# Will this change to a Trainium2 kernel pass its check?

The kernel runs 3 model parts in a row (mamba780, stable3, mt5d) on the 8 cores of one Trainium2 chip. It is written with Tile and Bass and kept as a source tree under src/, which a build step joins into one file. The check builds it, runs it in the instruction-level simulator with the race detector on, and compares the outputs with a reference. The source before the change passes.

## The change

~~~diff
--- /dev/null
+++ b/src/common/clock.py
@@ -0,0 +1,10 @@
+from src.common.arena import BF16
+COLUMNS = 256
+def warm(g, bank, count):
+    k, out = g.consts, g.arena.bank(bank)[:, :COLUMNS]
+    for _ in range(count):
+        g.nc.tensor.matmul(out, k.ident[:], k.ones32[:].bitcast(BF16), start=True, stop=True)
+    if count:
+        g.pe.up(g.nc.tensor.matmul(out, k.ident[:], k.ones32[:].bitcast(BF16), start=True, stop=True))
+        g.finished(k.ident, k.ones32, g.arena.pairs[bank // 2])
+
--- a/src/mamba780/finish.py
+++ b/src/mamba780/finish.py
@@ -2,10 +2,10 @@
 from src.common.arena import F32
 from src.mamba780 import config as c
 Act, Alu, Axis = mybir.ActivationFunctionType, mybir.AluOpType, mybir.AxisListType
-def finish(g, p):
+def finish(g, p, at):
     nc, k, pe, act, dve = g.nc, g.consts, g.pe, g.act, g.dve
     ps = g.arena.bank(0)[:, :c.OUT]
-    sq = dve.up(nc.vector.tensor_reduce(p.sq[:], p.every[:, :, c.OUT:].bitcast(F32).rearrange("p r c -> p (r c)"), Axis.X, Alu.add))
+    sq = at.arrived = dve.up(nc.vector.tensor_reduce(p.sq[:], p.every[:, :, c.OUT:].bitcast(F32).rearrange("p r c -> p (r c)"), Axis.X, Alu.add))
     nc.scalar.wait_ge(dve.sem, sq)
     log = act.up(nc.scalar.activation(p.sq_log[:], p.sq[:], Act.Ln, scale=1.0 / c.INNER, bias=k.eps5[:]))
     nc.scalar.wait_ge(act.sem, log)
--- a/src/mamba780/gate.py
+++ b/src/mamba780/gate.py
@@ -4,7 +4,7 @@
 def gate(g, p, at):
     nc, pe, act, dve = g.nc, g.pe, g.act, g.dve
     shape = [128, c.TILES, 128]
-    ps = g.arena.bank(5)[:, :c.OWN].rearrange("p (m t) -> p m t", m=c.TILES)
+    ps = g.arena.bank(3)[:, :c.OWN].rearrange("p (m t) -> p m t", m=c.TILES)
     nc.tensor.wait_ge(*at.w_z)
     for m in range(c.TILES):
         for kt in range(c.KT):
@@ -18,5 +18,5 @@
     sg = dve.up(nc.vector.scalar_tensor_tensor(p.sg[:], p.gate_tanh[:], 1.0, p.gate[:], Alu.add, Alu.mult))
     nc.vector.wait_ge(dve.sem, max(sg, at.vectors))
     at.sg = dve.up(nc.vector.tensor_tensor(p.sgo[:], p.sg[:], p.g_o.unsqueeze(2).to_broadcast(shape), Alu.mult))
-    g.finished(p.w_z, p.xt, p.gate, p.gate_tanh, p.sg, p.sgo, g.vectors.columns, p.rb, g.arena.pairs[2])
+    g.finished(p.w_z, p.xt, p.gate, p.gate_tanh, p.sg, p.sgo, g.vectors.columns, p.rb, g.arena.pairs[1])
 
--- a/src/mamba780/load.py
+++ b/src/mamba780/load.py
@@ -21,7 +21,7 @@
 def weights(g, p, ins, at, pid):
     u = ins["mamba780_w_u"].rearrange("(p k) c -> p k c", k=c.KT)
     at.w_pair = g.stream.load(p.w_pair, p.w_pair[:], u[:, :, c.INNER:])
+    at.w_z = g.stream.load(p.w_z, p.w_z[:], ins["mamba780_w_z"].rearrange("(p k) c -> p k c", k=c.KT))
     at.w_val = g.stream.load(p.w_val, p.w_val[:], u[:, :, bass.ds(pid * c.OWN, c.OWN)])
-    at.w_z = g.stream.load(p.w_z, p.w_z[:], ins["mamba780_w_z"].rearrange("(p k) c -> p k c", k=c.KT))
     at.w_o = g.stream.load(p.w_o, p.w_o[:], ins["mamba780_w_o"].rearrange("(j p) c -> p j c", p=128))
 
--- a/src/schedule.py
+++ b/src/schedule.py
@@ -2,6 +2,7 @@
 from concourse import mybir
 import concourse.bass as bass
 from src.common import consts
+from src.common.clock import warm
 from src.common.tables import EXP_TANH, LOG_EXP, switch
 from src.mamba780 import conv, decay, finish, gate, links, mix
 from src.mamba780 import load as m_load
@@ -28,48 +29,56 @@
         m_load.weights(g, m, ins, at, at.pid)
         at.rows = g.stream.vectors("rows", nc.sync, g.vectors.loads)
         g.stream.vectors("s_vectors", nc.sync, s_load.vectors(s, ins))
-        s_load.cache(g, s.k, ins["stable3_k_past"])
-        s_load.projections(g, s, ins)
+        s_load.cache(g, s.k[:3], ins["stable3_k_past"])
         switch(g, LOG_EXP)
         at.ready = consts.build(g)
         at.cleared = links.clear(g, m)
         masks.masks(g, s, at)
+        nc.tensor.wait_ge(g.pool.sem, at.ready["ones32"])
+        warm(g, 5, 14)
         conv.diagonals(g, m, at, range(3, 5), at.early, 7)
         m_norm.norm(g, m, at)
         decay.steps(g, m, at)
         switch(g, EXP_TANH)
         conv.diagonals(g, m, at, range(0, 3), at.late, 6)
         at.pair = conv.conv(g, m, at, m.w_pair, at.w_pair, (3, 2), (4, 5))
+        at.vectors = g.vectors.turn(g, at.rows, 2)
+        decay.fade(g, m, at)
+        gate.gate(g, m, at)
+        links.links(g, m, at)
         conv.skips(g, m, at)
-        decay.fade(g, m, at)
-        links.links(g, m, at)
         at.val = conv.conv(g, m, at, m.w_val, at.w_val, (0, 3), (6, 7))
         links.weighted(g, m, at)
-        at.vectors = g.vectors.turn(g, at.rows, 2)
-        gate.gate(g, m, at)
         mix.mix(g, m, at)
         mix.parts(g, m, at)
         switch(g, LOG_EXP)
     x.deal(m.every[:].bitcast(INT32), m.mine[:].bitcast(INT32), "R p S c -> S p R c")
     with g.section("turn a"):
-        turns.turn("ADADADADAD")
+        turns.turn("ADADAD", 0)
     with g.section("mamba out"):
-        finish.finish(g, m)
+        finish.finish(g, m, at)
+        nc.sync.wait_ge(g.dve.sem, at.arrived)
+        s_load.cache(g, s.k[:4], ins["stable3_k_past"], 3)
     x.gather(m.y0[:], m.y[:], "R p c -> S p R c")
     nc.gpsimd.dma_start(out=by_core(outs[0][:, :]), in_=m.y0[:])
     with g.section("turn b"):
-        turns.turn("ADADADADAD")
+        turns.turn("ADADAD", 2)
 def stable(g, m, s, t, at, x, ins, outs, turns):
     nc = g.nc
     with g.section("attention"):
         own = s_load.residual(g, s, m.y0, nc.gpsimd.partition_id())
         s_norm.stats(g, s, at, m.y0)
-        turns.turn("DA")
+        nc.sync.wait_ge(g.dve.sem, at.arrived)
+        s_load.cache(g, s.k, ins["stable3_k_past"], 4)
+        s_load.projections(g, s, ins)
+        turns.turn("DA", 2)
         s_norm.norm(g, s, at, m.y0)
-        turns.turn("ADA")
-        project.project(g, s, at, range(0, 2))
-        turns.turn("DADAD")
-        project.project(g, s, at, range(2, 5))
+        turns.turn("ADADADAD", 2)
+        project.project(g, s, at, range(0, 1))
+        turns.turn("DADA", 0)
+        project.project(g, s, at, range(1, 3))
+        turns.turn("DADA", 0)
+        project.project(g, s, at, range(3, 5))
         v_loads = s_load.cache(g, s.v[:5], ins["stable3_v_past"])
         nc.sync.wait_ge(g.pe.sem, at.h_read)
         s_load.head_weights(g, s, ins, at.pid)
@@ -77,13 +86,25 @@
         nc.sync.wait_ge(g.dve.sem, at.h)
         v_loads += s_load.cache(g, s.v, ins["stable3_v_past"], 5)
         values.clear(g, s, at)
-        project.keep_values(g, s, at)
-        project.turn(g, s, at)
+        project.turn(g, s, at, 0)
         queries.queries(g, s, at)
+        project.turn(g, s, at, 1)
+        project.product(g, s, at)
         softmax.new_scores(g, s, at)
+        scored = []
         for n in range(sc.THIRDS):
+            if n == 2:
+                scores.rows(g, s, at, 0, scored[0])
             scores.scores(g, s, at, turns, n)
-            softmax.softmax(g, s, at, n)
+            scored.append(at.scored)
+        softmax.powers(g, s, at, 0)
+        scores.rows(g, s, at, 1, scored[1])
+        softmax.weights(g, s, at, 0)
+        softmax.powers(g, s, at, 1)
+        scores.rows(g, s, at, 2, scored[2])
+        softmax.weights(g, s, at, 1)
+        softmax.powers(g, s, at, 2)
+        softmax.weights(g, s, at, 2)
         for n in range(sc.THIRDS):
             values.values(g, s, at, v_loads, n)
         values.new_weights(g, s, at)
@@ -117,9 +138,6 @@
         own_attention.scores(g, t, at)
         own_attention.mix(g, t, at)
     x.gather(every1, t.mix[:], "R p t -> S p R t")
-    with g.section("rest out"):
-        out.out(g, s, s.y_rest, s.x_rest, s.wo_rest, 2, sc.REST_OUT)
-    x.gather(t.rests[:], s.y_rest[:], "R p c -> S p R c")
     with g.section("cross attention"):
         halves = add_out.add_out(g, t, at, t.every1, t.wo, t.x, t.x1)
         t_norm.norm(g, t, at, t.x1, 1, halves)
@@ -134,6 +152,9 @@
         cross_attention.softmax(g, t, at)
         cross_attention.mix(g, t, at)
     x.gather(every2, t.cmix[:], "R p t -> S p R t")
+    with g.section("rest out"):
+        out.out(g, s, s.y_rest, s.x_rest, s.wo_rest, 2, sc.REST_OUT)
+    x.gather(t.rests[:], s.y_rest[:], "R p c -> S p R c")
     with g.section("forward"):
         halves = add_out.add_out(g, t, at, t.every2, t.wco, t.x1, t.x2)
         for half in halves:
@@ -154,7 +175,7 @@
     x.gather(t.last[:], t.y[:], "R p c -> S p R c")
     nc.sync.dma_start(out=by_core(outs[2][:, :]), in_=t.last[:])
 def run(g, m, s, t, x, ins, outs):
-    at = SimpleNamespace(pb={}, st={}, diag={})
+    at = SimpleNamespace(pb={}, st={}, diag={}, powers={})
     m.g_o = g.vectors.add(ins["mamba780_g_o"])
     t.gains = [g.vectors.add(ins["mt5d_" + name]) for name in ("g_a", "g_c", "g_m")]
     turns = keys.Keys(g, s)
--- a/src/stable3/keys.py
+++ b/src/stable3/keys.py
@@ -1,9 +1,10 @@
 from src.common.arena import BF16
+from src.common.clock import warm
 from src.stable3 import config as c
 class Keys:
     def __init__(self, g, p):
         self.g, self.p, self.count, self.free, self.turned, self.open = g, p, 0, [None, None], {}, None
-    def turn(self, engines):
+    def turn(self, engines, warm_bank=None):
         g = self.g
         nc, pe, act, dve = g.nc, g.pe, g.act, g.dve
         if self.open is not g.open:
@@ -19,6 +20,8 @@
             for i in range(8):
                 last = nc.tensor.transpose(ps[:, 128 * i:128 * i + 128], flat[:, 128 * i:128 * i + 128], g.consts.ident[:])
             done = pe.up(last)
+            if warm_bank is not None:
+                warm(g, warm_bank, 2)
             count, engine, copy = (act, nc.scalar, nc.scalar.copy) if letter == "A" else (dve, nc.vector, nc.vector.tensor_copy)
             engine.wait_ge(pe.sem, done)
             self.free[side] = self.turned[letter] = count.sem, count.up(copy(flat, ps))
--- a/src/stable3/norm.py
+++ b/src/stable3/norm.py
@@ -7,7 +7,7 @@
     x = y0[:].rearrange("p r c -> p (r c)")
     at.sin = pool.up(nc.gpsimd.tensor_scalar(p.turn[:, 1, :c.ROT], p.turn[:, 1, :c.ROT], -1.0, None, Alu.mult))
     at.gain = pool.up(nc.gpsimd.tensor_copy(p.gain[:], p.gb[:]))
-    sums = dve.up(nc.vector.tensor_reduce(p.sums[:], x.rearrange("p (i c) -> p i c", i=3), Axis.X, Alu.add))
+    sums = at.arrived = dve.up(nc.vector.tensor_reduce(p.sums[:], x.rearrange("p (i c) -> p i c", i=3), Axis.X, Alu.add))
     nc.vector.wait_ge(dve.sem, sums)
     mean = dve.up(nc.vector.scalar_tensor_tensor(p.sums[:], p.sums[:], 1.0, p.weights[:], Alu.mult, Alu.mult, accum_out=p.mean[:]))
     nc.scalar.wait_ge(dve.sem, mean)
@@ -29,7 +29,7 @@
     nc.tensor.wait_ge(dve.sem, at.h)
     nc.vector.wait_ge(pool.sem, at.gain)
     nc.scalar.wait_ge(pool.sem, at.gain)
-    for bank, tiles in ((0, range(0, 7)), (1, range(7, 13)), (5, range(13, c.KT))):
+    for bank, tiles in ((0, range(0, 6)), (1, range(6, 14)), (5, range(14, c.KT))):
         ps = g.arena.bank(bank, BF16)
         for i, kt in enumerate(tiles):
             turned = nc.tensor.transpose(ps[:, 128 * i:128 * i + 128], p.h[:, kt::c.KT], k.ident[:])
--- a/src/stable3/plan.py
+++ b/src/stable3/plan.py
@@ -17,8 +17,8 @@
             ("gb", [128, 2, c.KT], BF16), ("gain", [128, 2, c.KT], F32), ("turn", [c.B, 2, 2 * c.ROT], BF16),
             ("sums", [128, 3], F32), ("weights", [128, 3], F32), ("mean", [128, 1], F32), ("sq", [128, 2], F32), ("var", [128, 1], F32),
             ("log", [128, 1], F32), ("rstd", [128, 1], F32),
-            ("ht", [128, c.KT, c.B], BF16), ("qk", [c.B, 2, c.HEADS, c.HEAD], F32), ("swap", [c.B, 2, c.HEADS, 2, c.ROT], F32),
-            ("q", [c.B, c.OWN], BF16), ("v_new", [c.B, c.OWN], BF16), ("s_new", [c.B, c.HEADS], F32),
+            ("ht", [128, c.KT, c.B], BF16), ("qk", [c.B, 2, c.OWN], BF16), ("straight", [c.B, 2, c.HEADS, 2 * c.ROT], F32), ("swap", [c.B, 2, c.HEADS, 2, c.ROT], F32),
+            ("v_new", [c.B, c.OWN], BF16), ("s_new", [c.B, c.HEADS], F32),
             ("qt", [c.HEAD, c.B, c.HEADS], BF16), ("shift", [c.HEAD, 320], BF16),
             ("new", [128, c.THIRDS], F32), ("top", [128, c.THIRDS], F32), ("shift_by", [128, c.THIRDS], F32), ("total", [128, c.THIRDS], F32),
             ("p_new", [128, c.THIRDS], F32), ("inverse", [128, c.THIRDS], F32),
--- a/src/stable3/project.py
+++ b/src/stable3/project.py
@@ -13,35 +13,33 @@
                                     start=kt == 0, stop=kt == c.KT - 1)
     at.qkv = pe.up(last)
     g.finished(p.ht, *p.w[groups.start:groups.stop], *g.arena.pairs[1:3])
-def keep_values(g, p, at):
-    nc, pe, act = g.nc, g.pe, g.act
+def turn(g, p, at, i):
+    nc, pe, act, dve = g.nc, g.pe, g.act, g.dve
+    ps = g.arena.bank(2 + i)[:c.B, :c.OWN].rearrange("p (h e) -> p h e", h=c.HEADS)
+    out = p.qk[:, i].rearrange("p (h e) -> p h e", h=c.HEADS)
+    nc.vector.wait_ge(pe.sem, at.qkv)
+    nc.vector.wait_ge(g.pool.sem, at.sin)
+    shape = [c.B, c.HEADS, 2 * c.ROT]
+    dve.up(nc.vector.tensor_tensor(p.straight[:, i], ps[:, :, :2 * c.ROT], p.turn[:, 0, :].unsqueeze(1).to_broadcast(shape), Alu.mult))
+    for s in range(2):
+        sin = p.turn[:, 1, c.ROT * s:c.ROT * (s + 1)].unsqueeze(1).to_broadcast([c.B, c.HEADS, c.ROT])
+        crossed = dve.up(nc.vector.tensor_tensor(p.swap[:, i, :, s, :], ps[:, :, c.ROT * (1 - s):c.ROT * (2 - s)], sin, Alu.mult))
+    plain = dve.up(nc.vector.tensor_copy(out[:, :, 2 * c.ROT:], ps[:, :, 2 * c.ROT:]))
+    nc.vector.wait_ge(dve.sem, crossed)
+    at.turned = dve.up(nc.vector.tensor_tensor(out[:, :, :2 * c.ROT], p.straight[:, i], p.swap[:, i].rearrange("p h s r -> p h (s r)"), Alu.add))
+    g.finished(p.qk, p.turn, p.straight, p.swap, g.arena.pairs[1])
+def product(g, p, at):
+    nc, pe, act, dve = g.nc, g.pe, g.act, g.dve
     nc.scalar.wait_ge(pe.sem, at.qkv)
     act.up(nc.scalar.copy(p.v_new[:], g.arena.bank(4)[:c.B, :c.OWN]))
-    g.finished(p.v_new, g.arena.pairs[2])
-def turn(g, p, at):
-    nc, pe, act, dve = g.nc, g.pe, g.act, g.dve
-    both = g.arena.pairs[1][:c.B].rearrange("p (s x) -> p s x", s=2)[:, :, :c.OWN].rearrange("p s (h e) -> p s h e", h=c.HEADS)
-    nc.vector.wait_ge(pe.sem, at.qkv)
-    shape = [c.B, 2, c.HEADS, 2 * c.ROT]
-    straight = dve.up(nc.vector.tensor_tensor(p.qk[:, :, :, :2 * c.ROT], both[:, :, :, :2 * c.ROT], p.turn[:, 0, :].unsqueeze(1).unsqueeze(1).to_broadcast(shape), Alu.mult))
-    nc.vector.wait_ge(g.pool.sem, at.sin)
-    for s in range(2):
-        other = both[:, :, :, c.ROT * (1 - s):c.ROT * (2 - s)]
-        sin = p.turn[:, 1, c.ROT * s:c.ROT * (s + 1)].unsqueeze(1).unsqueeze(1).to_broadcast([c.B, 2, c.HEADS, c.ROT])
-        crossed = dve.up(nc.vector.tensor_tensor(p.swap[:, :, :, s, :], other, sin, Alu.mult))
-    plain = dve.up(nc.vector.tensor_copy(p.qk[:, :, :, 2 * c.ROT:], both[:, :, :, 2 * c.ROT:]))
-    nc.vector.wait_ge(dve.sem, crossed)
-    turned = p.qk[:, :, :, :2 * c.ROT]
-    added = dve.up(nc.vector.tensor_tensor(turned, turned, p.swap[:].rearrange("p i h s r -> p i h (s r)"), Alu.add))
-    nc.vector.wait_ge(dve.sem, added)
-    at.q = dve.up(nc.vector.tensor_copy(p.q[:], p.qk[:, 0].rearrange("p h e -> p (h e)")))
-    product = dve.up(nc.vector.tensor_tensor(p.product[:], p.qk[:, 0], p.qk[:, 1], Alu.mult))
-    nc.vector.wait_ge(dve.sem, product)
+    nc.vector.wait_ge(dve.sem, at.turned)
+    both = dve.up(nc.vector.tensor_tensor(p.product[:].rearrange("p h e -> p (h e)"), p.qk[:, 0], p.qk[:, 1], Alu.mult))
+    nc.vector.wait_ge(dve.sem, both)
     summed = dve.up(nc.vector.tensor_reduce(p.s_new[:], p.product[:], Axis.X, Alu.add))
     nc.vector.wait_ge(dve.sem, summed)
     shape = [c.B, 2, 16, 2]
     new = p.s_new[:].rearrange("p (a l) -> p a l", a=2).unsqueeze(2).to_broadcast(shape)
     for q in range(2):
         at.s_spread = dve.up(nc.vector.tensor_tensor(p.s_spread[:, q], p.by_seq[:, q].unsqueeze(1).unsqueeze(3).to_broadcast(shape), new, Alu.mult))
-    g.finished(p.qk, p.turn, p.swap, p.q, p.product, p.s_new, p.s_spread, p.by_seq, g.arena.pairs[1])
+    g.finished(p.v_new, p.qk, p.product, p.s_new, p.s_spread, p.by_seq, g.arena.pairs[2])
 
--- a/src/stable3/queries.py
+++ b/src/stable3/queries.py
@@ -3,9 +3,9 @@
 def queries(g, p, at):
     nc, k, pe, act, dve = g.nc, g.consts, g.pe, g.act, g.dve
     ps = g.arena.bank(5, BF16)[:c.HEAD, :c.HEADS * c.B]
-    nc.tensor.wait_ge(dve.sem, at.q)
+    nc.tensor.wait_ge(dve.sem, at.turned)
     for h in range(c.HEADS):
-        last = nc.tensor.transpose(ps[:, c.B * h:c.B * h + c.B], p.q[:, c.HEAD * h:c.HEAD * h + c.HEAD], k.ident[:c.B, :c.B])
+        last = nc.tensor.transpose(ps[:, c.B * h:c.B * h + c.B], p.qk[:, 0, c.HEAD * h:c.HEAD * h + c.HEAD], k.ident[:c.B, :c.B])
     done = pe.up(last)
     nc.vector.wait_ge(pe.sem, done)
     qt = dve.up(nc.vector.tensor_copy(p.qt[:], ps.rearrange("p (h b) -> p b h", h=c.HEADS)))
@@ -21,5 +21,5 @@
         engine.wait_ge(pe.sem, done)
         free[side] = count.sem, count.up(copy(p.qb[:, i].rearrange("p m x -> p (m x)"), out))
     at.qb = free
-    g.finished(p.q, p.qt, p.shift, p.qb, k.ident, g.arena.pairs[0], g.arena.pairs[2])
+    g.finished(p.qk, p.qt, p.shift, p.qb, k.ident, g.arena.pairs[0], g.arena.pairs[2])
 
--- a/src/stable3/scores.py
+++ b/src/stable3/scores.py
@@ -17,10 +17,14 @@
                                     start=(i % 8, j) == (0, 0), stop=(i % 8, j) == (7, 4), skip_group_check=True)
             done += count
     at.scored = pe.up(last)
-    nc.vector.wait_ge(pe.sem, at.scored)
+    g.finished(p.qb, *p.k[2 * n:2 * n + 2], banks)
+def rows(g, p, at, n, scored):
+    nc, pe, dve = g.nc, g.pe, g.dve
+    banks = g.arena.pairs[(1, 0, 1)[n]]
+    nc.vector.wait_ge(pe.sem, scored)
     for quarter in range(4):
         quad = slice(32 * quarter, 32 * quarter + 32)
         src = banks[quad, :].rearrange("p (i s x l) -> p x s i l", s=c.LOW, x=4, l=2)[:, quarter]
         at.st[n] = dve.up(nc.vector.transpose(p.st[quad, n, :], src))
-    g.finished(p.qb, p.st, *p.k[2 * n:2 * n + 2], banks)
+    g.finished(p.st, banks)
 
--- a/src/stable3/softmax.py
+++ b/src/stable3/softmax.py
@@ -11,8 +11,8 @@
     nc.scalar.wait_ge(pe.sem, done)
     at.new = act.up(nc.scalar.copy(p.new[:], ps))
     g.finished(p.s_spread, p.third, p.new, p.by_side, p.mask, g.arena.pairs[0])
-def softmax(g, p, at, n):
-    nc, act, dve, pool = g.nc, g.act, g.dve, g.pool
+def powers(g, p, at, n):
+    nc, act, dve = g.nc, g.act, g.dve
     one = slice(n, n + 1)
     nc.vector.wait_ge(dve.sem, max(at.st[n], at.mask))
     nc.vector.wait_ge(act.sem, at.new)
@@ -22,8 +22,12 @@
     shift = dve.up(nc.vector.tensor_scalar(p.shift_by[:, one], p.top[:, one], -c.SCALE, None, Alu.mult))
     nc.scalar.wait_ge(dve.sem, shift)
     act.up(nc.scalar.activation(p.e[:, n, :], p.st[:, n, :], Act.Exp, bias=p.shift_by[:, one], scale=c.SCALE, accum_out=p.total[:, one]))
-    powers = act.up(nc.scalar.activation(p.p_new[:, one], p.new[:, one], Act.Exp, bias=p.shift_by[:, one], scale=c.SCALE))
-    nc.vector.wait_ge(act.sem, powers)
+    at.powers[n] = act.up(nc.scalar.activation(p.p_new[:, one], p.new[:, one], Act.Exp, bias=p.shift_by[:, one], scale=c.SCALE))
+    g.finished(p.top, p.st, p.mask, p.shift_by, p.e, p.total, p.p_new, p.new)
+def weights(g, p, at, n):
+    nc, act, dve, pool = g.nc, g.act, g.dve, g.pool
+    one = slice(n, n + 1)
+    nc.vector.wait_ge(act.sem, at.powers[n])
     total = dve.up(nc.vector.tensor_tensor(p.total[:, one], p.total[:, one], p.p_new[:, one], Alu.add))
     nc.vector.wait_ge(dve.sem, total)
     inverse = dve.up(nc.vector.reciprocal(p.inverse[:, one], p.total[:, one]))
@@ -35,5 +39,5 @@
     for quarter in range(4):
         quad = slice(32 * quarter, 32 * quarter + 32)
         at.pb[n] = dve.up(nc.vector.transpose(p.pb[quad, n, :, :, 2 * quarter:2 * quarter + 2], p.p[quad, n, :].rearrange("p (s x) -> p s x", s=c.LOW)))
-    g.finished(p.top, p.st, p.mask, p.shift_by, p.e, p.total, p.p_new, p.inverse, p.p, p.pb, p.new)
+    g.finished(p.e, p.total, p.p_new, p.inverse, p.p, p.pb)
 
~~~

## Review

The change reorders loads, moves PSUM banks and adds warm matmuls. It shows the old order: all keys load in mamba, and turns run ten, ten and ten. How does src/common/section.py make engines and finished tiles ordered inside and between sections?

~~~text
$ cat -n src/common/section.py | sed -n '1,33p'
1	class Count:
2	    def __init__(self, tc, name):
3	        self.sem, self.n = tc.alloc_semaphore(name), 0
4	    def up(self, instruction):
5	        instruction.then_inc(self.sem, 1)
6	        self.n += 1
7	        return self.n
8	class Program:
9	    def __init__(self, tc, arena, consts, vectors, stream):
10	        self.tc, self.nc, self.arena, self.consts, self.vectors, self.stream = tc, tc.nc, arena, consts, vectors, stream
11	        self.pe, self.act, self.dve, self.pool = (Count(tc, n) for n in ("pe", "act", "dve", "pool"))
12	        self.open = None
13	    def section(self, name):
14	        return Section(self, name)
15	    def finished(self, *tensors):
16	        for count in (self.pe, self.act, self.dve, self.pool):
17	            if count.n:
18	                self.open.done.setdefault((count.sem, count.n), []).extend(t[:] for t in tensors)
19	class Section:
20	    def __init__(self, program, name):
21	        self.program, self.done = program, {}
22	        self.guard = program.tc.tile_critical(name=name, done=self.done)
23	    def __enter__(self):
24	        p = self.program
25	        for count in (p.pe, p.act, p.dve, p.pool):
26	            count.n = 0
27	        p.open = self
28	        p.stream.enter(self.done)
29	        self.guard.__enter__()
30	        return self
31	    def __exit__(self, *error):
32	        self.program.open = None
33	        return self.guard.__exit__(*error)
~~~

The change does not say how a load waits for its destination. How does src/common/stream.py issue loads and count their semaphores?

~~~text
$ cat -n src/common/stream.py | sed -n '1,24p'
1	DEPTH = 8
2	class Stream:
3	    def __init__(self, tc):
4	        self.tc, self.nc = tc, tc.nc
5	        self.ring = [tc.alloc_semaphore(f"load{i}") for i in range(DEPTH)]
6	        self.counts, self.issued, self.done = [0] * DEPTH, 0, None
7	    def enter(self, done):
8	        self.counts, self.done = [0] * DEPTH, done
9	    def load(self, tensor, out, source):
10	        slot = self.issued % DEPTH
11	        sem = self.ring[slot]
12	        if self.counts[slot]:
13	            self.nc.sync.wait_ge(sem, self.counts[slot])
14	        self.nc.sync.dma_start(out=out, in_=source).then_inc(sem, 16)
15	        self.issued += 1
16	        self.counts[slot] += 16
17	        self.done[(sem, self.counts[slot])] = [tensor[:]]
18	        return sem, self.counts[slot]
19	    def vectors(self, name, engine, loads, *sources):
20	        sem, count = self.tc.alloc_semaphore(name), 16 * len(loads)
21	        for _, out, source in loads:
22	            engine.dma_start(out=out, in_=source).then_inc(sem, 16)
23	        self.done[(sem, count)] = [t[:] for t in {id(t): t for t in [*sources, *(t for t, _, _ in loads)]}.values()]
24	        return sem, count
~~~

The lines of stream.py showed a ring of eight load semaphores waited on by sync. Which sizes does src/stable3/config.py give?

~~~text
$ cat -n src/stable3/config.py | sed -n '1,26p'
1	B = 96
2	PAIRS = B // 2
3	D = 2560
4	INNER, REPEAT = 1536, 1024
5	KT = D // 128
6	GROUP = 4
7	HEADS = 4
8	HEAD = 80
9	ROT = 10
10	LOW = 8
11	ROW = HEAD * LOW
12	OWN = HEADS * HEAD
13	EPS = 1e-6
14	SCALE = 0.111803399
15	HEAD_OUT, MID_OUT, TAIL_OUT = 96, 96, 128
16	REST_OUT = MID_OUT + TAIL_OUT
17	THIRDS, IN_THIRD = 3, 16
18	SPAN = 32 * LOW
19	HIDE = -1e30
20	IN_TILE = 8
21	IN_LOAD = 4
22	TURNS = IN_TILE * ROW // 1024
23	CUTS = []
24	for _j in range(5):
25	    _first, _last = 128 * _j // HEAD, (128 * _j + 127) // HEAD
26	    CUTS.append((_first, [128 * _j - HEAD * s for s in range(_first, _last + 1)]))
~~~

The change slices loads by s.k[:3], s.k[:4] and a fourth argument. How does src/stable3/load.py issue the cache, projections and later loads, and what are the arguments?

~~~text
$ grep -rnE . src/stable3/load.py
1:import concourse.bass as bass
2:from src.stable3 import config as c
3:def vectors(p, ins):
4:    def get(name):
5:        return ins["stable3_" + name]
6:    loads = [(p.gb, p.gb[:, i, :], get(name).rearrange("(p k) -> p k", k=c.KT)) for i, name in enumerate(("g_a", "b_a"))]
7:    for i, name in enumerate(("cos", "sin")):
8:        for s in range(2):
9:            loads.append((p.turn, p.turn[:, i, c.ROT * s:c.ROT * (s + 1)], get(name)[0:1, :].to_broadcast([c.B, c.ROT])))
10:    return loads
11:def projections(g, p, ins):
12:    for i, tile in enumerate(p.w):
13:        for j, name in enumerate(("w_q", "w_k", "w_v")):
14:            rows = ins["stable3_" + name].rearrange("(p k) c -> p k c", k=c.KT)[:, c.GROUP * i:c.GROUP * (i + 1), :]
15:            g.stream.load(tile, tile[:, j], rows)
16:def cache(g, tiles, source, start=0):
17:    tickets = []
18:    for first in range(c.IN_TILE * start, c.IN_TILE * len(tiles), c.IN_LOAD):
19:        tile, at = tiles[first // c.IN_TILE][:].rearrange("p (m x) -> p m x", x=c.ROW), first % c.IN_TILE
20:        rows = source[2 * first:2 * (first + c.IN_LOAD)].rearrange("(m q) h (hi lo) e -> (q h hi) m (lo e)", q=2, lo=c.LOW)
21:        tickets.append(g.stream.load(tiles[first // c.IN_TILE], tile[:, at:at + c.IN_LOAD, :], rows))
22:    return tickets
23:def head_weights(g, p, ins, pid):
24:    rows = ins["stable3_w_o"].rearrange("(k p) c -> p k c", p=c.HEAD)
25:    g.stream.load(p.wo_head, p.wo_head[:], rows[:, :, bass.ds(pid * c.HEAD_OUT, c.HEAD_OUT)])
26:def rest_weights(g, p, ins, pid):
27:    rows = ins["stable3_w_o"].rearrange("(k p) c -> p k c", p=c.HEAD)
28:    g.stream.load(p.wo_rest, p.wo_rest[:, :, :c.MID_OUT], rows[:, :, bass.ds(pid * c.MID_OUT + 768, c.MID_OUT)])
29:    g.stream.load(p.wo_rest, p.wo_rest[:, :, c.MID_OUT:], rows[:, :, bass.ds(pid * c.TAIL_OUT + c.INNER, c.TAIL_OUT)])
30:def residual(g, p, y0, pid):
31:    flat = y0[32:].rearrange("p r c -> p (r c)")
32:    return g.stream.vectors("s_own", g.nc.gpsimd, [
33:        (p.x_head, p.x_head[:], flat[:, bass.ds(pid * c.HEAD_OUT, c.HEAD_OUT)]),
34:        (p.x_rest, p.x_rest[:, :c.MID_OUT], flat[:, bass.ds(pid * c.MID_OUT + 768, c.MID_OUT)]),
35:        (p.x_rest, p.x_rest[:, c.MID_OUT:], flat[:, bass.ds(pid * c.TAIL_OUT, c.TAIL_OUT)]),
36:    ], y0)
~~~

The change shows turns.turn called with letters, and keys.py only in part. How does src/stable3/keys.py count tiles, choose banks, wait for free copies and finish the keys?

~~~text
$ grep -rnE . src/stable3/keys.py
1:from src.common.arena import BF16
2:from src.stable3 import config as c
3:class Keys:
4:    def __init__(self, g, p):
5:        self.g, self.p, self.count, self.free, self.turned, self.open = g, p, 0, [None, None], {}, None
6:    def turn(self, engines):
7:        g = self.g
8:        nc, pe, act, dve = g.nc, g.pe, g.act, g.dve
9:        if self.open is not g.open:
10:            self.open, self.free, self.turned = g.open, [None, None], {}
11:        start = self.count // c.TURNS
12:        for letter in engines:
13:            tile, at = self.p.k[self.count // c.TURNS], self.count % c.TURNS
14:            flat = tile[:, 1024 * at:1024 * at + 1024]
15:            side = self.count % 2
16:            ps = g.arena.bank(6 + side, BF16)
17:            if self.free[side]:
18:                nc.tensor.wait_ge(*self.free[side])
19:            for i in range(8):
20:                last = nc.tensor.transpose(ps[:, 128 * i:128 * i + 128], flat[:, 128 * i:128 * i + 128], g.consts.ident[:])
21:            done = pe.up(last)
22:            count, engine, copy = (act, nc.scalar, nc.scalar.copy) if letter == "A" else (dve, nc.vector, nc.vector.tensor_copy)
23:            engine.wait_ge(pe.sem, done)
24:            self.free[side] = self.turned[letter] = count.sem, count.up(copy(flat, ps))
25:            self.count += 1
26:        g.finished(g.consts.ident, g.arena.pairs[3], *self.p.k[start:-(-self.count // c.TURNS)])
~~~

Keys.turn waits for nothing that its key tile's load sets when that load is started in its own section, and stream.load returns tickets. The change loads s.k from tile 4 and w in the attention section that uses them: hazard one. Where do the docs treat tile_critical?

~~~text
$ grep -rnE 'tile_critical|manual_schedule' docs
(library or docs, not printed)
~~~

The last printed lines of keys.py show the turn's own waits, on self.free and pe alone. Which waits stand in src/stable3/project.py before its matmuls read p.w and p.ht, and which bank does each group use?

~~~text
$ cat -n src/stable3/project.py | sed -n '1,46p'
1	from concourse import mybir
2	from src.stable3 import config as c
3	Act, Alu, Axis = mybir.ActivationFunctionType, mybir.AluOpType, mybir.AxisListType
4	def project(g, p, at, groups):
5	    nc, pe, act, dve = g.nc, g.pe, g.act, g.dve
6	    if 0 in groups:
7	        nc.tensor.wait_ge(dve.sem, at.ht_dve)
8	        nc.tensor.wait_ge(act.sem, at.ht_act)
9	    for kt in range(c.GROUP * groups.start, c.GROUP * groups.stop):
10	        tile = p.w[kt // c.GROUP]
11	        for i in range(3):
12	            last = nc.tensor.matmul(g.arena.bank(2 + i)[:c.B, :c.OWN], p.ht[:, kt, :], tile[:, i, kt % c.GROUP, :],
13	                                    start=kt == 0, stop=kt == c.KT - 1)
14	    at.qkv = pe.up(last)
15	    g.finished(p.ht, *p.w[groups.start:groups.stop], *g.arena.pairs[1:3])
16	def keep_values(g, p, at):
17	    nc, pe, act = g.nc, g.pe, g.act
18	    nc.scalar.wait_ge(pe.sem, at.qkv)
19	    act.up(nc.scalar.copy(p.v_new[:], g.arena.bank(4)[:c.B, :c.OWN]))
20	    g.finished(p.v_new, g.arena.pairs[2])
21	def turn(g, p, at):
22	    nc, pe, act, dve = g.nc, g.pe, g.act, g.dve
23	    both = g.arena.pairs[1][:c.B].rearrange("p (s x) -> p s x", s=2)[:, :, :c.OWN].rearrange("p s (h e) -> p s h e", h=c.HEADS)
24	    nc.vector.wait_ge(pe.sem, at.qkv)
25	    shape = [c.B, 2, c.HEADS, 2 * c.ROT]
26	    straight = dve.up(nc.vector.tensor_tensor(p.qk[:, :, :, :2 * c.ROT], both[:, :, :, :2 * c.ROT], p.turn[:, 0, :].unsqueeze(1).unsqueeze(1).to_broadcast(shape), Alu.mult))
27	    nc.vector.wait_ge(g.pool.sem, at.sin)
28	    for s in range(2):
29	        other = both[:, :, :, c.ROT * (1 - s):c.ROT * (2 - s)]
30	        sin = p.turn[:, 1, c.ROT * s:c.ROT * (s + 1)].unsqueeze(1).unsqueeze(1).to_broadcast([c.B, 2, c.HEADS, c.ROT])
31	        crossed = dve.up(nc.vector.tensor_tensor(p.swap[:, :, :, s, :], other, sin, Alu.mult))
32	    plain = dve.up(nc.vector.tensor_copy(p.qk[:, :, :, 2 * c.ROT:], both[:, :, :, 2 * c.ROT:]))
33	    nc.vector.wait_ge(dve.sem, crossed)
34	    turned = p.qk[:, :, :, :2 * c.ROT]
35	    added = dve.up(nc.vector.tensor_tensor(turned, turned, p.swap[:].rearrange("p i h s r -> p i h (s r)"), Alu.add))
36	    nc.vector.wait_ge(dve.sem, added)
37	    at.q = dve.up(nc.vector.tensor_copy(p.q[:], p.qk[:, 0].rearrange("p h e -> p (h e)")))
38	    product = dve.up(nc.vector.tensor_tensor(p.product[:], p.qk[:, 0], p.qk[:, 1], Alu.mult))
39	    nc.vector.wait_ge(dve.sem, product)
40	    summed = dve.up(nc.vector.tensor_reduce(p.s_new[:], p.product[:], Axis.X, Alu.add))
41	    nc.vector.wait_ge(dve.sem, summed)
42	    shape = [c.B, 2, 16, 2]
43	    new = p.s_new[:].rearrange("p (a l) -> p a l", a=2).unsqueeze(2).to_broadcast(shape)
44	    for q in range(2):
45	        at.s_spread = dve.up(nc.vector.tensor_tensor(p.s_spread[:, q], p.by_seq[:, q].unsqueeze(1).unsqueeze(3).to_broadcast(shape), new, Alu.mult))
46	    g.finished(p.qk, p.turn, p.swap, p.q, p.product, p.s_new, p.s_spread, p.by_seq, g.arena.pairs[1])
~~~

Docs lines listed pointed to 02-tile.md for critical sections; the printed project.py itself waits only on ht before reading p.w. Does a section wait for a load that its own body starts?

~~~text
$ cat -n docs/trainium-docs/programming-models/02-tile.md | sed -n '104,182p'
(library or docs, not printed)
~~~

Lines 118 and 169 of 02-tile.md showed that Tile adds no waits between the instructions of a section body and that their order is left to the kernel. The change places fade, vectors.turn, gate and links between conv and skips. Which banks, ticks and waits does src/mamba780/links.py use, and does the moved links keep its orders?

~~~text
$ cat -n src/mamba780/links.py | sed -n '1,35p'
1	from concourse import mybir
2	from src.common.arena import BF16
3	from src.mamba780 import config as c
4	Alu = mybir.AluOpType
5	def clear(g, p):
6	    nc, pool = g.nc, g.pool
7	    pool.up(nc.gpsimd.memset(p.wide[:, :, 0:3], 0.0))
8	    cleared = pool.up(nc.gpsimd.memset(p.vd[:], 0.0))
9	    g.finished(p.wide, p.vd)
10	    return cleared
11	def links(g, p, at):
12	    nc, k, pe, act, dve = g.nc, g.consts, g.pe, g.act, g.dve
13	    ps = g.arena.bank(2)[:, :128]
14	    nc.tensor.wait_ge(dve.sem, at.pair)
15	    done = pe.up(nc.tensor.matmul(ps, p.ut[:, 3, :], p.ut[:, 4, :], start=True, stop=True))
16	    nc.vector.wait_ge(pe.sem, done)
17	    gm = dve.up(nc.vector.tensor_tensor(p.gm[:], ps, k.upto32[:], Alu.mult))
18	    nc.vector.wait_ge(dve.sem, gm)
19	    nc.vector.wait_ge(act.sem, at.fade)
20	    at.link = dve.up(nc.vector.tensor_tensor(p.link[:], p.fade[:], p.gm[:].unsqueeze(1).to_broadcast([128, c.HEADS, 128]), Alu.mult))
21	    g.finished(p.ut, p.gm, p.fade, p.link, k.upto32, g.arena.pairs[1])
22	def weighted(g, p, at):
23	    nc, k, pe, dve, pool = g.nc, g.consts, g.pe, g.dve, g.pool
24	    ps = g.arena.bank(3, BF16)[:, :c.OWN]
25	    nc.tensor.wait_ge(dve.sem, at.val)
26	    for m in range(c.TILES):
27	        last = nc.tensor.transpose(ps[:, 128 * m:128 * m + 128], p.ut[:, m, :], k.ident[:])
28	    done = pe.up(last)
29	    nc.vector.wait_ge(pe.sem, done)
30	    nc.vector.wait_ge(pool.sem, at.cleared)
31	    for e in range(2):
32	        at.vd = dve.up(nc.vector.tensor_tensor(
33	            p.vd[:, e::2, 64 * e:64 * e + 64], ps.rearrange("p (j e c) -> p j e c", e=2, c=64)[:, :, e, :],
34	            p.dt[:, e::2].unsqueeze(2).to_broadcast([128, c.TILES, 64]), Alu.mult))
35	    g.finished(p.ut, p.vd, p.dt, k.ident, g.arena.pairs[1])
~~~

The gate lines in the change wait for at.vectors and read rb, and vectors.turn uses a bank passed as two. What does src/common/vectors.py wait for and write in bank 2?

~~~text
$ cat -n src/common/vectors.py | sed -n '1,22p'
1	from src.common.arena import BF16, F32
2	ROWS = 64
3	class Vectors:
4	    def __init__(self, region):
5	        self.rows = region.take("vector_rows", [ROWS, 128], BF16)
6	        self.columns = region.take("vector_columns", [128, ROWS], F32)
7	        self.used, self.loads = 0, []
8	    def add(self, source):
9	        n = source.shape[0] // 128
10	        first, self.used = self.used, self.used + n
11	        assert self.used <= ROWS
12	        self.loads.append((self.rows, self.rows[first:first + n, :], source.rearrange("(k p) -> k p", p=128)))
13	        return self.columns[:, first:first + n]
14	    def turn(self, g, ticket, bank):
15	        nc, pe, dve = g.nc, g.pe, g.dve
16	        ps = g.arena.bank(bank, BF16)[:, :ROWS]
17	        nc.tensor.wait_ge(*ticket)
18	        done = pe.up(nc.tensor.transpose(ps[:, :self.used], self.rows[:self.used, :], g.consts.ident[:self.used, :self.used]))
19	        nc.vector.wait_ge(pe.sem, done)
20	        ready = dve.up(nc.vector.tensor_copy(self.columns[:, :self.used], ps[:, :self.used]))
21	        g.finished(self.rows, self.columns, g.consts.ident, g.arena.pairs[bank // 2])
22	        return ready
~~~

Vectors.turn reads bank 2 on vector, and links writes bank 2 on tensor after waiting only for at.pair: hazard two. Does src/mamba780/gate.py give tensor a later wait on vector, and who reads its bank, moved from 5 to 3?

~~~text
$ cat -n src/mamba780/gate.py | sed -n '1,21p'
1	from concourse import mybir
2	from src.mamba780 import config as c
3	Act, Alu = mybir.ActivationFunctionType, mybir.AluOpType
4	def gate(g, p, at):
5	    nc, pe, act, dve = g.nc, g.pe, g.act, g.dve
6	    shape = [128, c.TILES, 128]
7	    ps = g.arena.bank(5)[:, :c.OWN].rearrange("p (m t) -> p m t", m=c.TILES)
8	    nc.tensor.wait_ge(*at.w_z)
9	    for m in range(c.TILES):
10	        for kt in range(c.KT):
11	            last = nc.tensor.matmul(ps[:, m, :], p.w_z[:, kt, 128 * m:128 * m + 128], p.xt[:, kt, :], start=kt == 0, stop=kt == c.KT - 1)
12	    done = pe.up(last)
13	    nc.vector.wait_ge(pe.sem, done)
14	    half = dve.up(nc.vector.scalar_tensor_tensor(p.gate[:], ps, 0.5, p.rb[:].unsqueeze(1).to_broadcast(shape), Alu.mult, Alu.mult))
15	    nc.scalar.wait_ge(dve.sem, half)
16	    tanh = act.up(nc.scalar.activation(p.gate_tanh[:], p.gate[:], Act.Tanh))
17	    nc.vector.wait_ge(act.sem, tanh)
18	    sg = dve.up(nc.vector.scalar_tensor_tensor(p.sg[:], p.gate_tanh[:], 1.0, p.gate[:], Alu.add, Alu.mult))
19	    nc.vector.wait_ge(dve.sem, max(sg, at.vectors))
20	    at.sg = dve.up(nc.vector.tensor_tensor(p.sgo[:], p.sg[:], p.g_o.unsqueeze(2).to_broadcast(shape), Alu.mult))
21	    g.finished(p.w_z, p.xt, p.gate, p.gate_tanh, p.sg, p.sgo, g.vectors.columns, p.rb, g.arena.pairs[2])
~~~

The links, vectors and gate lines leave one other place between vectors.turn and links in the new order, the fade. Does decay.fade in src/mamba780/decay.py make tensor wait for the vector copy of bank 2?

~~~text
$ cat -n src/mamba780/decay.py | sed -n '1,36p'
1	from concourse import mybir
2	from src.mamba780 import config as c
3	Act, Alu = mybir.ActivationFunctionType, mybir.AluOpType
4	def steps(g, p, at):
5	    nc, k, pe, act, dve = g.nc, g.consts, g.pe, g.act, g.dve
6	    ps = g.arena.bank(3)[:, :c.HEADS]
7	    nc.tensor.wait_ge(dve.sem, at.xt)
8	    for kt in range(c.KT):
9	        last = nc.tensor.matmul(ps, p.xt[:, kt, :], p.w_dt[:, kt, :], start=kt == 0, stop=kt == c.KT - 1)
10	    done = pe.up(last)
11	    nc.vector.wait_ge(pe.sem, done)
12	    z = at.z = dve.up(nc.vector.scalar_tensor_tensor(p.z[:], ps, p.rstd[:], p.dt_bias[:], Alu.mult, Alu.add))
13	    nc.scalar.wait_ge(dve.sem, z)
14	    size = act.up(nc.scalar.activation(p.z_abs[:], p.z[:], Act.Abs))
15	    nc.scalar.wait_ge(act.sem, size)
16	    power = act.up(nc.scalar.activation(p.z_exp[:], p.z_abs[:], Act.Exp, scale=-1.0))
17	    nc.scalar.wait_ge(act.sem, power)
18	    act.up(nc.scalar.activation(p.z_log[:], p.z_exp[:], Act.Ln, bias=1.0))
19	    ea = act.up(nc.scalar.activation(p.ea[:], p.a_log[:], Act.Exp))
20	    nc.vector.wait_ge(act.sem, ea)
21	    dt = at.dt = dve.up(nc.vector.scalar_tensor_tensor(p.dt[:], p.z[:], 0.0, p.z_log[:], Alu.max, Alu.add))
22	    nc.vector.wait_ge(dve.sem, dt)
23	    adt = dve.up(nc.vector.scalar_tensor_tensor(p.adt[:], p.dt[:], -1.0, p.ea[:], Alu.mult, Alu.mult))
24	    nc.vector.wait_ge(dve.sem, adt)
25	    shape = [128, c.HEADS, 128]
26	    at.adt_up = dve.up(nc.vector.tensor_tensor(p.adt_up[:], k.upto32[:].unsqueeze(1).to_broadcast(shape), p.adt[:].unsqueeze(2).to_broadcast(shape), Alu.mult))
27	    g.finished(p.xt, p.w_dt, p.z, p.z_abs, p.z_exp, p.z_log, p.dt, p.ea, p.adt, p.adt_up, p.rstd, p.dt_bias, p.a_log, k.upto32, g.arena.pairs[1])
28	def fade(g, p, at):
29	    nc, k, pe, act, dve = g.nc, g.consts, g.pe, g.act, g.dve
30	    nc.tensor.wait_ge(dve.sem, at.adt_up)
31	    for bank, first, n in ((0, 0, 4), (1, 4, 2)):
32	        ps = g.arena.bank(bank)[:, :128 * n]
33	        done = pe.up(nc.tensor.matmul(ps, k.after32[:], p.adt_up[:, first:first + n, :].rearrange("p h t -> p (h t)"), start=True, stop=True))
34	        nc.scalar.wait_ge(pe.sem, done)
35	        at.fade = act.up(nc.scalar.activation(p.fade[:, first:first + n, :].rearrange("p h t -> p (h t)"), ps, Act.Exp))
36	    g.finished(p.adt_up, p.fade, k.after32, g.arena.pairs[0])
~~~

Lines 28 to 36 of decay.py and 8 to 12 of gate.py give tensor no wait on the copy of vectors.py line 20, so hazard two stays open. Hazards one and two should fire by the lines read. What does the run of the changed kernel report?

## Verdict

1. The change loads key tiles 4 and 5 and every w tile inside the attention section, delays key tile 3, warms PE, and moves gate, fade, vectors.turn and links ahead of skips.
2. Before, those loads ran in the mamba section ahead of "turn a", and Tile ordered later sections' uses of those tiles behind the ring semaphores that stream.py line 17 lists. 02-tile.md lines 118 and 169 leave order inside one body to the kernel.
3. Now turns 12 to 29 run in attention, with five turns to a tile, so turn 20 (after 6 + 6 + 2 + 6) reads tile 4. keys.py lines 17 to 20 and project.py lines 6 to 12 wait for none of the loads that the attention body starts. The tickets that load.py line 22 returns for key tiles 4 and 5 are dropped. PE reads k[4], k[5] and w unordered with their DMAs. This weighs most.
4. vectors.py line 20 reads bank 2 on DVE; links.py line 15 then writes bank 2 on PE after waiting only for at.pair, an earlier DVE count. decay.py line 30 and gate.py line 8 add no wait on the copy. This is a second unordered pair, in the section ahead of "turn a".
5. Closed: tile 3 loads in an earlier section than its turn. Bank 3 is closed too: weighted waits at.val, behind gate's DVE read.
6. Open: the later PSUM order of scores.rows, the moved rest out, and whether slow loads give an unwritten read instead; a data race is likelier.

Forecast: data race.

## The check

~~~text
tile_stack_mamba780_stable3_mt5d.py: 43 modules, 1515 lines
E   concourse.bass_interp.WorkerRaceCondition: Worker process crashed during simulation: 1 (exit code 1), 2 (exit code 1), 3 (exit code 1), 4 (exit code 1), 5 (exit code 1), 6 (exit code 1), 7 (exit code 1), 8 (exit code 1)
E   Worker 1 raised bass_rust.PsumBankConflict: PSUM bank conflict (core 0): PE WRITE(pair1) and the earlier DVE READ(pair1) both use PSUM bank 2, partitions 0-31, and nothing orders them: the earlier instruction is DVE instruction #28 and engine PE is only synchronized with DVE instructions through #27. Two engines may not access one 2048-byte PSUM bank within the same 32-partition quadrant at the same time, reads included and whether or not their bytes overlap (here partitions 0-127 on DVE and 0-127 on PE): the bank is one single-ported RAM per partition and the hardware does not arbitrate. On trn2 the NEFF runs to completion and NRT reports TRAINIUM_NC_ERROR_TYPE_PSUM_COLLISION (NRT_EXEC_COMPLETED_WITH_ERR, code 1004), a colliding read can return corrupted data and a colliding Activation or DVE write is mostly dropped; measured for every pairing of a PE write, an Activation read or write and a DVE read or write in one block, clean across quadrants and across banks. Order the two with a semaphore wait, or put them on different banks. (neuron-cc's scheduler fences such pairs, in a p
E   Prior Instruction I-506 : DVE TensorCopy wait:S[pe]>=10 out=[dt.float32@timed_kernel/vector_columns_103_set:[[64, 128], [1, 21]]] in=[dt.bfloat16@pair1_set:[[2048, 128], [1, 21]]]  update:S[dve]++1 layer=timed_kernel
E   Current Instruction I-560 :  PE Matmult wait:S[dve]>=27 out=[dt.float32@pair1_set:[[1024, 128], [1, 128]]] in=[dt.bfloat16@timed_kernel/m_ut_137_set+512:[[640, 128], [1, 128]], dt.bfloat16@timed_kernel/m_ut_137_set+384:[[640, 128], [1, 128]]] start_tensor_calc=True stop_tensor_calc=True tile_size=(128, 128) tile_position=(0, 0)  update:S[pe]++1 layer=timed_kernel
E   Prior READ AP: PhysicalAccessPattern(ap=[[2048, 128], [1, 21]], offset=0, dtype=dt.bfloat16, dynamic_ap_info=None, memref='pair1', memsetref='pair1_set', shape_register=None, bass_ap=None)
E   Current WRITE AP: PhysicalAccessPattern(ap=[[1024, 128], [1, 128]], offset=0, dtype=dt.float32, dynamic_ap_info=None, memref='pair1', memsetref='pair1_set', shape_register=None, bass_ap=None)
E   Prior Instruction Traceback:
E     File "test_sim_stack_mamba780_stable3_mt5d.py", line 1161, in test_tile_stack_mamba780_stable3_mt5d
E       _rtest()
E     File "test_sim_stack_mamba780_stable3_mt5d.py", line 867, in test_tile_stack_mamba780_stable3_mt5d
E       _ret = tile_stack_mamba780_stable3_mt5d_kernel(tc, ins, outs)
E     File "src/main.py:33, in tile_stack_mamba780_stable3_mt5d_kernel
E       schedule__run(g, m, s, t, common_exchange__Exchange(cc), ins, outs)
E     File "src/schedule.py:182, in schedule__run
E       schedule__mamba(g, m, s, at, x, ins, outs, turns)
E     File "src/schedule.py:45, in schedule__mamba
E       at.vectors = g.vectors.turn(g, at.rows, 2)
E     File "src/common/vectors.py:20, in turn
E       ready = dve.up(nc.vector.tensor_copy(self.columns[:, :self.used], ps[:, :self.used]))
E   Current Instruction Traceback:
E     File "test_sim_stack_mamba780_stable3_mt5d.py", line 1161, in test_tile_stack_mamba780_stable3_mt5d
E       _rtest()
E     File "test_sim_stack_mamba780_stable3_mt5d.py", line 867, in test_tile_stack_mamba780_stable3_mt5d
E       _ret = tile_stack_mamba780_stable3_mt5d_kernel(tc, ins, outs)
E     File "src/main.py:33, in tile_stack_mamba780_stable3_mt5d_kernel
E       schedule__run(g, m, s, t, common_exchange__Exchange(cc), ins, outs)
E     File "src/schedule.py:182, in schedule__run
E       schedule__mamba(g, m, s, at, x, ins, outs, turns)
E     File "src/schedule.py:48, in schedule__mamba
E       mamba780_links__links(g, m, at)
E     File "src/mamba780/links.py:15, in mamba780_links__links
E       done = pe.up(nc.tensor.matmul(ps, p.ut[:, 3, :], p.ut[:, 4, :], start=True, stop=True))
E   (The other workers' errors are in this exception's `raised`, and on stderr.)
1 failed
~~~

## Finding the cause

The output shows links line 15 on PE writing bank 2 after a wait for 27 of DVE, while the copy is DVE 28: hazard two fired. The moved rest out is still open. Which tiles does src/mt5d/plan.py take from the keys, values and spare regions?

~~~text
$ cat -n src/mt5d/plan.py | sed -n '1,34p'
1	from src.common.arena import BF16, F32
2	from src.mt5d import config as c
3	class Plan:
4	    def __init__(self, r, spare):
5	        def take(region, name, shape, dtype):
6	            setattr(self, name, region.take("t_" + name, shape, dtype))
7	        keys, values = r.keys.again(), r.values.again()
8	        for name, shape in (
9	            ("wq", [128, c.KT, c.QK]), ("wk", [128, c.KT, c.QK]), ("wv", [128, c.KT, c.OWN]), ("wo", [c.OWN, 8, c.D]),
10	            ("mem", [128, c.MT, c.D]), ("wck", [128, c.KT, c.QK]), ("wcv", [128, c.KT, c.OWN]), ("wcq", [128, c.KT, c.QK]),
11	            ("wco", [c.OWN, 8, c.D]), ("wg", [128, c.KT, c.HID]), ("wu", [128, c.KT, c.HID]), ("wd", [128, c.HT, c.D]),
12	            ("x", [c.T, 8, c.OWN]), ("every1", [c.OWN, 8 * c.T]), ("every2", [c.OWN, 8 * c.T]),
13	            ("every3", [c.T, 8, c.OWN]), ("last", [c.T, 8, c.OWN]), ("rests", [c.T, 8, 224]),
14	        ):
15	            take(keys, name, shape, BF16)
16	        for name, shape in (
17	            ("qt", [128, 2, c.T]),
18	            ("v", [c.T, 2, c.OWN]),
19	            ("cv", [128, c.MT, 2, c.OWN]),
20	            ("hide", [c.T, 2, c.T]),
21	        ):
22	            take(spare, name, shape, BF16)
23	        for name, shape, dtype in (
24	            ("junk", [c.T, c.D], BF16), ("ssq", [c.T, 1], F32), ("log", [c.T, 1], F32), ("rstd", [c.T, 1], F32), ("rdiag", [c.T, c.T], F32),
25	            ("rb", [128, c.T], F32), ("xt", [128, c.KT, c.T], BF16), ("kt", [128, c.T], BF16),
26	            ("top", [c.T, 2], F32), ("tops", [c.T, 4], F32), ("bias", [c.T, 2], F32), ("total", [c.T, 2], F32), ("totals", [c.T, 4], F32), ("inverse", [c.T, 2], F32),
27	            ("e", [c.T, 2, c.T], BF16), ("p", [c.T, 2, c.T], BF16), ("pt", [c.T, 2 * c.T], BF16), ("mix", [c.OWN, c.T], BF16),
28	            ("mt", [128, c.KT, c.MEM], BF16), ("ckt", [128, c.MEM], BF16), ("ce", [c.T, 2, c.MEM], BF16), ("cp", [c.T, 2, c.MEM], BF16),
29	            ("cpt", [128, 2, c.MT * c.T], BF16), ("cmix", [c.OWN, c.T], BF16),
30	            ("x1", [c.T, c.D], BF16), ("x2", [c.T, c.D], BF16), ("x2_own", [c.T, c.OWN], BF16),
31	            ("gate", [128, c.HT, c.T], F32), ("act", [128, c.HT, c.T], F32), ("up", [128, c.HT, c.T], F32), ("hid", [128, c.HT, c.T], BF16),
32	            ("parts", [c.T, 8, c.OWN], BF16), ("y", [c.T, c.OWN], BF16),
33	        ):
34	            take(values, name, shape, dtype)
~~~

The output names only bank 2, so later sections did not show. The warm matmuls, key loads and weights of the attention remain. What does the changed src/schedule.py set between lines 22 and 100, including the attention?

~~~text
$ cat -n src/schedule.py | sed -n '22,100p'
22	def mamba(g, m, s, at, x, ins, outs, turns):
23	    nc = g.nc
24	    with g.section("mamba in"):
25	        at.x = g.stream.vectors("m_x", nc.scalar, [(m.x, m.x[:], ins["mamba780_x"][:, :])])
26	        at.early = g.stream.vectors("m_early", nc.scalar, m_load.early(m, ins))
27	        at.pid = nc.sync.partition_id()
28	        at.late = g.stream.vectors("m_late", nc.sync, m_load.late(m, ins, at.pid))
29	        m_load.weights(g, m, ins, at, at.pid)
30	        at.rows = g.stream.vectors("rows", nc.sync, g.vectors.loads)
31	        g.stream.vectors("s_vectors", nc.sync, s_load.vectors(s, ins))
32	        s_load.cache(g, s.k[:3], ins["stable3_k_past"])
33	        switch(g, LOG_EXP)
34	        at.ready = consts.build(g)
35	        at.cleared = links.clear(g, m)
36	        masks.masks(g, s, at)
37	        nc.tensor.wait_ge(g.pool.sem, at.ready["ones32"])
38	        warm(g, 5, 14)
39	        conv.diagonals(g, m, at, range(3, 5), at.early, 7)
40	        m_norm.norm(g, m, at)
41	        decay.steps(g, m, at)
42	        switch(g, EXP_TANH)
43	        conv.diagonals(g, m, at, range(0, 3), at.late, 6)
44	        at.pair = conv.conv(g, m, at, m.w_pair, at.w_pair, (3, 2), (4, 5))
45	        at.vectors = g.vectors.turn(g, at.rows, 2)
46	        decay.fade(g, m, at)
47	        gate.gate(g, m, at)
48	        links.links(g, m, at)
49	        conv.skips(g, m, at)
50	        at.val = conv.conv(g, m, at, m.w_val, at.w_val, (0, 3), (6, 7))
51	        links.weighted(g, m, at)
52	        mix.mix(g, m, at)
53	        mix.parts(g, m, at)
54	        switch(g, LOG_EXP)
55	    x.deal(m.every[:].bitcast(INT32), m.mine[:].bitcast(INT32), "R p S c -> S p R c")
56	    with g.section("turn a"):
57	        turns.turn("ADADAD", 0)
58	    with g.section("mamba out"):
59	        finish.finish(g, m, at)
60	        nc.sync.wait_ge(g.dve.sem, at.arrived)
61	        s_load.cache(g, s.k[:4], ins["stable3_k_past"], 3)
62	    x.gather(m.y0[:], m.y[:], "R p c -> S p R c")
63	    nc.gpsimd.dma_start(out=by_core(outs[0][:, :]), in_=m.y0[:])
64	    with g.section("turn b"):
65	        turns.turn("ADADAD", 2)
66	def stable(g, m, s, t, at, x, ins, outs, turns):
67	    nc = g.nc
68	    with g.section("attention"):
69	        own = s_load.residual(g, s, m.y0, nc.gpsimd.partition_id())
70	        s_norm.stats(g, s, at, m.y0)
71	        nc.sync.wait_ge(g.dve.sem, at.arrived)
72	        s_load.cache(g, s.k, ins["stable3_k_past"], 4)
73	        s_load.projections(g, s, ins)
74	        turns.turn("DA", 2)
75	        s_norm.norm(g, s, at, m.y0)
76	        turns.turn("ADADADAD", 2)
77	        project.project(g, s, at, range(0, 1))
78	        turns.turn("DADA", 0)
79	        project.project(g, s, at, range(1, 3))
80	        turns.turn("DADA", 0)
81	        project.project(g, s, at, range(3, 5))
82	        v_loads = s_load.cache(g, s.v[:5], ins["stable3_v_past"])
83	        nc.sync.wait_ge(g.pe.sem, at.h_read)
84	        s_load.head_weights(g, s, ins, at.pid)
85	        nc.sync.wait_ge(*own)
86	        nc.sync.wait_ge(g.dve.sem, at.h)
87	        v_loads += s_load.cache(g, s.v, ins["stable3_v_past"], 5)
88	        values.clear(g, s, at)
89	        project.turn(g, s, at, 0)
90	        queries.queries(g, s, at)
91	        project.turn(g, s, at, 1)
92	        project.product(g, s, at)
93	        softmax.new_scores(g, s, at)
94	        scored = []
95	        for n in range(sc.THIRDS):
96	            if n == 2:
97	                scores.rows(g, s, at, 0, scored[0])
98	            scores.scores(g, s, at, turns, n)
99	            scored.append(at.scored)
100	        softmax.powers(g, s, at, 0)
~~~

What do the lines of lib/concourse/tile.py say of done and accesses inside one critical body?

~~~text
$ grep -rnE 'done=|critical.*(wait|DMA|dma)|same section|own section|within the (body|section)|inside the (body|section)' lib/concourse/tile.py
(library or docs, not printed)
~~~

The printed changed schedule loads tiles 4 and 5 and all of w at lines 72 and 73, and uses them at lines 76 to 81, with no ticket kept; tile.py showed nothing on it. Which banks does src/stable3/values.py write, behind which waits?

~~~text
$ cat -n src/stable3/values.py | sed -n '1,48p'
1	from concourse import mybir
2	from src.stable3 import config as c
3	Alu = mybir.AluOpType
4	def clear(g, p, at):
5	    nc, pe, pool = g.nc, g.pe, g.pool
6	    nc.gpsimd.wait_ge(pe.sem, at.qkv)
7	    at.pb_zero = pool.up(nc.gpsimd.memset(p.pb[:], 0.0))
8	    pool.up(nc.gpsimd.memset(p.every[:, 32 * c.B:], 0.0))
9	    g.finished(p.pb, p.every)
10	def new_weights(g, p, at):
11	    nc, k, pe, dve = g.nc, g.consts, g.pe, g.dve
12	    shape = [128, c.THIRDS, 32]
13	    nc.vector.wait_ge(dve.sem, at.p_new)
14	    pairs = p.by_pair[:].rearrange("p i q -> p (i q)").unsqueeze(1).to_broadcast(shape)
15	    spread = dve.up(nc.vector.tensor_tensor(p.p_spread[:], pairs, p.p_new[:].unsqueeze(2).to_broadcast(shape), Alu.mult))
16	    nc.tensor.wait_ge(dve.sem, spread)
17	    ps = g.arena.bank(1)[:c.B, :c.HEADS]
18	    done = pe.up(nc.tensor.matmul(ps, p.p_spread[:].rearrange("p n i -> p (n i)"), p.by_head[:].rearrange("p a l -> p (a l)"), start=True, stop=True))
19	    nc.vector.wait_ge(pe.sem, done)
20	    shape = [c.B, c.HEADS, c.B]
21	    at.new_diag = dve.up(nc.vector.tensor_tensor(p.new_diag[:], k.ident32[:c.B, :c.B].unsqueeze(1).to_broadcast(shape), ps.unsqueeze(2).to_broadcast(shape), Alu.mult))
22	    g.finished(p.p_spread, p.by_pair, p.p_new, p.by_head, p.new_diag, k.ident32, g.arena.pairs[0])
23	def values(g, p, at, tickets, n):
24	    nc, pe, dve = g.nc, g.pe, g.dve
25	    mix = g.arena.bank(5)[:, :c.HEADS * c.B].rearrange("p (h b) -> p b h", h=c.HEADS)
26	    nc.tensor.wait_ge(dve.sem, at.pb[n])
27	    for i in range(c.IN_THIRD):
28	        pair = c.IN_THIRD * n + i
29	        if pair % c.IN_LOAD == 0:
30	            nc.tensor.wait_ge(*tickets[pair // c.IN_LOAD])
31	        tile = p.v[pair // c.IN_TILE]
32	        for s in range(c.LOW):
33	            first, edge = c.ROW * (pair % c.IN_TILE) + c.HEAD * s, (pair % c.IN_LOAD, s) == (c.IN_LOAD - 1, c.LOW - 1)
34	            cols = c.HEAD if edge else 128
35	            last = nc.tensor.matmul(mix[:cols, 2 * pair:2 * pair + 2, :], tile[:, first:first + cols], p.pb[:, n, s, i, :],
36	                                    start=(pair, s) == (0, 0), stop=False, skip_group_check=True)
37	    pe.up(last)
38	    g.finished(p.pb, *p.v[2 * n:2 * n + 2], g.arena.pairs[2])
39	def finish(g, p, at):
40	    nc, pe, act, dve = g.nc, g.pe, g.act, g.dve
41	    mix = g.arena.bank(5)[:c.HEAD, :c.HEADS * c.B].rearrange("p (h b) -> p h b", h=c.HEADS)
42	    nc.tensor.wait_ge(dve.sem, at.new_diag)
43	    for h in range(c.HEADS):
44	        last = nc.tensor.matmul(mix[:, h, :], p.v_new[:, c.HEAD * h:c.HEAD * h + c.HEAD], p.new_diag[:, h, :], start=False, stop=h == 3, skip_group_check=True)
45	    done = pe.up(last)
46	    nc.vector.wait_ge(pe.sem, done)
47	    dve.up(nc.vector.tensor_copy(p.mix[:], mix))
48	    g.finished(p.v_new, p.new_diag, p.mix, g.arena.pairs[2])
~~~

The changed schedule puts rows, powers and weights of the thirds in a new order, behind new_scores. Which waits in the changed src/stable3/softmax.py keep the new scores, the powers and the weights behind the DVE reads of PSUM?

~~~text
$ cat -n src/stable3/softmax.py | sed -n '1,43p'
1	from concourse import mybir
2	from src.stable3 import config as c
3	Act, Alu, Axis = mybir.ActivationFunctionType, mybir.AluOpType, mybir.AxisListType
4	def new_scores(g, p, at):
5	    nc, pe, act, dve = g.nc, g.pe, g.act, g.dve
6	    at.mask = dve.up(nc.vector.tensor_scalar(p.mask[:], p.by_side[:].unsqueeze(1).unsqueeze(3).to_broadcast([128, c.LOW, 2, 16]), -c.HIDE, c.HIDE, Alu.mult, Alu.add))
7	    ps = g.arena.bank(0)[:, :c.THIRDS]
8	    nc.tensor.wait_ge(dve.sem, at.s_spread)
9	    nc.tensor.wait_ge(*at.qb[0])
10	    done = pe.up(nc.tensor.matmul(ps, p.s_spread[:].rearrange("p q a i l -> p (q a i l)"), p.third[:], start=True, stop=True))
11	    nc.scalar.wait_ge(pe.sem, done)
12	    at.new = act.up(nc.scalar.copy(p.new[:], ps))
13	    g.finished(p.s_spread, p.third, p.new, p.by_side, p.mask, g.arena.pairs[0])
14	def powers(g, p, at, n):
15	    nc, act, dve = g.nc, g.act, g.dve
16	    one = slice(n, n + 1)
17	    nc.vector.wait_ge(dve.sem, max(at.st[n], at.mask))
18	    nc.vector.wait_ge(act.sem, at.new)
19	    top = dve.up(nc.vector.tensor_tensor_reduce(p.st[:, n, :], p.st[:, n, :], p.mask[:].rearrange("p s l i -> p (s l i)"), 1.0, p.new[:, one],
20	                                                Alu.add, Alu.max, p.top[:, one]))
21	    nc.vector.wait_ge(dve.sem, top)
22	    shift = dve.up(nc.vector.tensor_scalar(p.shift_by[:, one], p.top[:, one], -c.SCALE, None, Alu.mult))
23	    nc.scalar.wait_ge(dve.sem, shift)
24	    act.up(nc.scalar.activation(p.e[:, n, :], p.st[:, n, :], Act.Exp, bias=p.shift_by[:, one], scale=c.SCALE, accum_out=p.total[:, one]))
25	    at.powers[n] = act.up(nc.scalar.activation(p.p_new[:, one], p.new[:, one], Act.Exp, bias=p.shift_by[:, one], scale=c.SCALE))
26	    g.finished(p.top, p.st, p.mask, p.shift_by, p.e, p.total, p.p_new, p.new)
27	def weights(g, p, at, n):
28	    nc, act, dve, pool = g.nc, g.act, g.dve, g.pool
29	    one = slice(n, n + 1)
30	    nc.vector.wait_ge(act.sem, at.powers[n])
31	    total = dve.up(nc.vector.tensor_tensor(p.total[:, one], p.total[:, one], p.p_new[:, one], Alu.add))
32	    nc.vector.wait_ge(dve.sem, total)
33	    inverse = dve.up(nc.vector.reciprocal(p.inverse[:, one], p.total[:, one]))
34	    nc.vector.wait_ge(dve.sem, inverse)
35	    scaled = dve.up(nc.vector.tensor_scalar(p.p[:, n, :], p.e[:, n, :], p.inverse[:, one], None, Alu.mult))
36	    at.p_new = dve.up(nc.vector.tensor_tensor(p.p_new[:, one], p.p_new[:, one], p.inverse[:, one], Alu.mult))
37	    nc.vector.wait_ge(dve.sem, scaled)
38	    nc.vector.wait_ge(pool.sem, at.pb_zero)
39	    for quarter in range(4):
40	        quad = slice(32 * quarter, 32 * quarter + 32)
41	        at.pb[n] = dve.up(nc.vector.transpose(p.pb[quad, n, :, :, 2 * quarter:2 * quarter + 2], p.p[quad, n, :].rearrange("p (s x) -> p s x", s=c.LOW)))
42	    g.finished(p.e, p.total, p.p_new, p.inverse, p.p, p.pb)
~~~

The changed schedule puts queries between the two turns of project, and scores reads at.qb. Which banks does the changed src/stable3/queries.py write, and which waits hold PE there?

~~~text
$ cat -n src/stable3/queries.py | sed -n '1,25p'
1	from src.common.arena import BF16
2	from src.stable3 import config as c
3	def queries(g, p, at):
4	    nc, k, pe, act, dve = g.nc, g.consts, g.pe, g.act, g.dve
5	    ps = g.arena.bank(5, BF16)[:c.HEAD, :c.HEADS * c.B]
6	    nc.tensor.wait_ge(dve.sem, at.turned)
7	    for h in range(c.HEADS):
8	        last = nc.tensor.transpose(ps[:, c.B * h:c.B * h + c.B], p.qk[:, 0, c.HEAD * h:c.HEAD * h + c.HEAD], k.ident[:c.B, :c.B])
9	    done = pe.up(last)
10	    nc.vector.wait_ge(pe.sem, done)
11	    qt = dve.up(nc.vector.tensor_copy(p.qt[:], ps.rearrange("p (h b) -> p b h", h=c.HEADS)))
12	    nc.tensor.wait_ge(dve.sem, qt)
13	    free = [None, None]
14	    for i, d in enumerate(d for _, cut in c.CUTS for d in cut):
15	        side = i % 2
16	        out = g.arena.bank(side)[:, :c.HEADS * c.B]
17	        if free[side]:
18	            nc.tensor.wait_ge(*free[side])
19	        done = pe.up(nc.tensor.matmul(out, p.shift[:, 128 + d:256 + d], p.qt[:].rearrange("p b h -> p (b h)"), start=True, stop=True))
20	        count, engine, copy = (act, nc.scalar, nc.scalar.copy) if side else (dve, nc.vector, nc.vector.tensor_copy)
21	        engine.wait_ge(pe.sem, done)
22	        free[side] = count.sem, count.up(copy(p.qb[:, i].rearrange("p m x -> p (m x)"), out))
23	    at.qb = free
24	    g.finished(p.qk, p.qt, p.shift, p.qb, k.ident, g.arena.pairs[0], g.arena.pairs[2])
~~~

Lines 8 and 9 of softmax.py show PE waiting for s_spread and at.qb[0] before new_scores writes bank 0; the waits for at.st[n] and at.new at lines 17 and 18 are on DVE. The load hazard of the attention stays. Does the kernel pass once links waits for the copy and PE waits for the loads?

The message names bank 2: links.py line 15 (PE) writes it after waiting for DVE 27, at.pair, while vectors.py line 20, DVE 28, reads it. Nothing orders the two. The change moved vectors.turn ahead of links at schedule.py lines 45 and 48; before, links came first and the turn stood behind a wait for at.val. Fade and gate hold PE only for at.adt_up and w_z. The same change also moved the loads of key tiles 4 and 5 and of w into the attention section (schedule.py lines 72 and 73), whose body itself has to order its reads of those tiles behind these loads (02-tile.md line 169); schedule.py line 72 and load.py line 15 drop the tickets. The run stopped before showing this, so it is likely the next race. Both missing orders are restored.

~~~diff
--- a/src/mamba780/links.py
+++ b/src/mamba780/links.py
@@ -11,7 +11,7 @@
 def links(g, p, at):
     nc, k, pe, act, dve = g.nc, g.consts, g.pe, g.act, g.dve
     ps = g.arena.bank(2)[:, :128]
-    nc.tensor.wait_ge(dve.sem, at.pair)
+    nc.tensor.wait_ge(dve.sem, max(at.pair, at.vectors))
     done = pe.up(nc.tensor.matmul(ps, p.ut[:, 3, :], p.ut[:, 4, :], start=True, stop=True))
     nc.vector.wait_ge(pe.sem, done)
     gm = dve.up(nc.vector.tensor_tensor(p.gm[:], ps, k.upto32[:], Alu.mult))
--- a/src/schedule.py
+++ b/src/schedule.py
@@ -69,8 +69,9 @@
         own = s_load.residual(g, s, m.y0, nc.gpsimd.partition_id())
         s_norm.stats(g, s, at, m.y0)
         nc.sync.wait_ge(g.dve.sem, at.arrived)
-        s_load.cache(g, s.k, ins["stable3_k_past"], 4)
-        s_load.projections(g, s, ins)
+        k_loads = s_load.cache(g, s.k, ins["stable3_k_past"], 4)
+        turns.loads = {4: k_loads[:2], 5: k_loads[2:]}
+        at.projections = s_load.projections(g, s, ins)
         turns.turn("DA", 2)
         s_norm.norm(g, s, at, m.y0)
         turns.turn("ADADADAD", 2)
--- a/src/stable3/keys.py
+++ b/src/stable3/keys.py
@@ -4,6 +4,7 @@
 class Keys:
     def __init__(self, g, p):
         self.g, self.p, self.count, self.free, self.turned, self.open = g, p, 0, [None, None], {}, None
+        self.loads = {}
     def turn(self, engines, warm_bank=None):
         g = self.g
         nc, pe, act, dve = g.nc, g.pe, g.act, g.dve
@@ -15,6 +16,8 @@
             flat = tile[:, 1024 * at:1024 * at + 1024]
             side = self.count % 2
             ps = g.arena.bank(6 + side, BF16)
+            for ticket in self.loads.get(self.count // c.TURNS, ()):
+                nc.tensor.wait_ge(*ticket)
             if self.free[side]:
                 nc.tensor.wait_ge(*self.free[side])
             for i in range(8):
--- a/src/stable3/load.py
+++ b/src/stable3/load.py
@@ -9,10 +9,12 @@
             loads.append((p.turn, p.turn[:, i, c.ROT * s:c.ROT * (s + 1)], get(name)[0:1, :].to_broadcast([c.B, c.ROT])))
     return loads
 def projections(g, p, ins):
+    tickets = []
     for i, tile in enumerate(p.w):
         for j, name in enumerate(("w_q", "w_k", "w_v")):
             rows = ins["stable3_" + name].rearrange("(p k) c -> p k c", k=c.KT)[:, c.GROUP * i:c.GROUP * (i + 1), :]
-            g.stream.load(tile, tile[:, j], rows)
+            tickets.append(g.stream.load(tile, tile[:, j], rows))
+    return tickets
 def cache(g, tiles, source, start=0):
     tickets = []
     for first in range(c.IN_TILE * start, c.IN_TILE * len(tiles), c.IN_LOAD):
--- a/src/stable3/project.py
+++ b/src/stable3/project.py
@@ -6,6 +6,8 @@
     if 0 in groups:
         nc.tensor.wait_ge(dve.sem, at.ht_dve)
         nc.tensor.wait_ge(act.sem, at.ht_act)
+    for ticket in at.projections[3 * groups.start:3 * groups.stop]:
+        nc.tensor.wait_ge(*ticket)
     for kt in range(c.GROUP * groups.start, c.GROUP * groups.stop):
         tile = p.w[kt // c.GROUP]
         for i in range(3):
~~~

The bank 2 conflict should be gone, since PE waits for DVE 28. In the attention, PE waits for the tickets of key tiles 4 and 5 and of w before it reads them. The check likely passes; the likeliest remaining failure is another order in the attention's later PSUM use.

~~~text
tile_stack_mamba780_stable3_mt5d.py: 43 modules, 1523 lines
Relative error of output 0 in the simulator: 3.768e-03
Relative error of output 1 in the simulator: 4.822e-03
Relative error of output 2 in the simulator: 7.800e-03
1 passed
~~~

The fix was run again with one part left out at a time (lines of the changed kernel):
- src/mamba780/links.py:14: needed; without it: E   concourse.bass_interp.WorkerRaceCondition: Worker process crashed during simulation: 1 (exit code 1), 2 (exit code 1), 3 (exit code 1), 4 (exit code 1), 5 (exit code 1), 6 (exit code 1), 7 (exit c
- src/schedule.py:72: needed; without it: E   AttributeError: 'types.SimpleNamespace' object has no attribute 'projections'
- src/stable3/keys.py:7: needed; without it: E   AttributeError: 'stable3_keys__Keys' object has no attribute 'loads'
- src/stable3/keys.py:18: needed; without it: E   concourse.bass_interp.WorkerRaceCondition: Worker process crashed during simulation: 1 (exit code 1), 3 (exit code 1), 4 (exit code 1), 5 (exit code 1), 6 (exit code 1), 7 (exit code 1), 8 (exit c
- src/stable3/load.py:12: needed; without it: E   NameError: name 'tickets' is not defined
- src/stable3/load.py:15: needed; without it: E   TypeError: 'NoneType' object is not subscriptable
- src/stable3/project.py:9: needed; without it: E   concourse.bass_interp.WorkerRaceCondition: Worker process crashed during simulation: 1 (exit code 1), 2 (exit code 1), 3 (exit code 1), 4 (exit code 1), 5 (exit code 1), 6 (exit code 1), 7 (exit c

## Why

The change put vectors.turn ahead of links. In its run worker 1 raised PsumBankConflict: PE writes bank 2 at links.py line 15 behind a wait for DVE 27, at.pair, while DVE instruction 28, the copy at vectors.py line 20, reads it. The change also loaded key tiles 4 and 5 and w in the attention section, where PE read them behind no ticket wait. With both orders restored the check passed; leaving out the wait in links.py, keys.py or project.py gave WorkerRaceCondition, but those cut-off messages name no accesses. In both versions that passed, the later of links and vectors.turn wrote bank 2 on PE behind a wait covering the earlier one's DVE read, and PE read key tiles 4 and 5 and w loaded in an earlier section or behind ticket waits; the changed kernel had neither.

Read before the verdict: src/common/section.py:1-33, src/common/stream.py:1-24, src/stable3/config.py:1-26, src/stable3/project.py:1-46, docs/trainium-docs/programming-models/02-tile.md:104-182, src/mamba780/links.py:1-35, src/common/vectors.py:1-22, src/mamba780/gate.py:1-21, src/mamba780/decay.py:1-36.
